# Will this change to a Trainium2 kernel pass its check?

The kernel runs 3 model parts in a row (unet, mamba780, pythia1b) on the 8 cores of one Trainium2 chip. It is written with Tile and Bass and kept as a source tree under src/, which a build step joins into one file. The check builds it, runs it in the instruction-level simulator with the race detector on, and compares the outputs with a reference. The source before the change passes.

## The change

~~~diff
--- a/src/mamba/mix.py
+++ b/src/mamba/mix.py
@@ -3,7 +3,7 @@
 from src.mamba.plan import G_O
 ALU = mybir.AluOpType
 TURN, SUM = (2, 3), (6, 7, 2)
-def turn(k, s, m, soft):
+def turn(k, s, m, soft, faded, fades):
     nc, a = k.nc, k.arena
     T, V, uc, vd, dt, half = nc.tensor, nc.vector, a["ma.uc"], a["ma.vd"], a["ma.dt"], a.half(TURN[m % 2])
     s.act.hold(T, soft[m])
@@ -11,7 +11,9 @@
         s.dve.hold(T, s.values[0])
     for i in range(3):
         ins = T.transpose(out=half[:, 128 * i : 128 * i + 128], in_=uc[:, m, 128 * i : 128 * i + 128], identity=a["ident"][:, :])
-    s.pe.hold(V, s.pe.up(ins))
+    n = s.pe.up(ins)
+    fades(m)
+    s.pe.hold(V, n)
     heads = lambda ap: ap.rearrange("p i (h e) -> p i h e", e=64)
     step = dt[:, :, 2 * m : 2 * m + 2].unsqueeze(3).to_broadcast([128, 3, 2, 64])
     src = half[:, 0:POS].rearrange("p (i c) -> p i c", i=3)
--- a/src/mamba/prep.py
+++ b/src/mamba/prep.py
@@ -30,7 +30,7 @@
         for c in range(10):
             ins = T.transpose(out=a.half(RES)[:, 32 * c : 32 * c + 32], in_=y0[2][96:128, 128 * c : 128 * c + 128], identity=ident[96:128, 96:128])
         kept = s.pe.up(ins)
-        busy(k, s, 8)
+        busy(k, s, 14)
         s.pe.hold(A, turned)
         s.pe.hold(V, turned)
         for b in (0, 1, 2, 3, 4):
--- a/src/mamba/project.py
+++ b/src/mamba/project.py
@@ -1,6 +1,5 @@
 from concourse import mybir
 from src.common.tables import EXP, SILU, SOFTPLUS, preload
-from src.common.warm import busy
 from src.mamba import decay, mix, plan, prep
 from src.mamba.config import GET, IN, POS, PUT, VAL
 ALU = mybir.AluOpType
@@ -38,8 +37,7 @@
             s.dve.hold(A, mixed[m])
             soft[m] = s.act.up(A.activation(out=uc[:, m, :], in_=acc[:, m, :], func=ACT.Silu))
         def gates(m):
-            scale(sg[:, m, :])
-            s.dve.hold(A)
+            s.dve.hold(A, zs[m])
             gated[m] = s.act.up(A.activation(out=sg[:, m, :], in_=sg[:, m, :], func=ACT.Silu))
         def links():
             s.act.hold(T, soft[GET])
@@ -49,63 +47,67 @@
                 ins = T.matmul(out, lhsT=uc[:, PUT, 128 * i : 128 * i + 128], rhs=uc[:, GET, 128 * i : POS], start=True, stop=True)
             s.pe.hold(A, s.pe.up(ins))
             s.act.up(A.copy(out=link[:, 0:384], in_=b0[:, 0:384]))
-            s.act.hold(V, s.act.up(A.copy(out=link[:, 384:768], in_=b1[:, 0:384])))
+            s.act.up(A.copy(out=link[:, 384:768], in_=b1[:, 0:384]))
+            return s.act.n
         def fades(m):
             for head in (2 * m, 2 * m + 1):
                 faded[head] = s.dve.up(V.tensor_tensor(out=fade[:, head, :], in0=fade[:, head, :], in1=link[:, :], op=ALU.mult))
         def spread(m):
             for head in (2 * m, 2 * m + 1):
                 decay.spread(k, s, head, ready, spent)
-        gated, faded = {}, {}
+        gated, faded, zs = {}, {}, []
         preload(k, SOFTPLUS)
         projected = decay.project(k, s)
         matmuls(wu, 128 * PUT)
-        matmuls(wu, 128 * GET)
         ready = decay.steps(k, s, projected)
         preload(k, EXP)
         keep = prep.scale(k, s)
         split = decay.turn(k, s, decay.sums(k, s, ready))
+        matmuls(wu, 128 * GET)
         keep()
         scale(x[:, 0, :])
+        ready = split()
+        convolve(PUT, True)
         scale(x[:, 1, :])
-        ready = split()
-        for m, sooner in ((0, PUT), (1, GET)):
-            matmuls(wu, 128 * m)
-            convolve(sooner, True)
-            spread(m)
+        matmuls(wu, 0)
+        spread(0)
+        convolve(GET, True)
+        matmuls(wu, 128)
+        spread(1)
         convolve(0)
         matmuls(wu, 256)
+        s.pe.done(wu)
         spread(2)
         convolve(1)
-        convolve(2)
-        s.pe.done(wu)
         preload(k, SILU)
         soften(PUT)
         soften(GET)
+        matmuls(wz, 0)
+        linked = links()
         soften(0)
-        matmuls(wz, 0)
-        gates(0)
+        soften(1)
+        convolve(2)
         matmuls(wz, 128)
-        links()
-        fades(0)
-        mix.turn(k, s, 0, soft)
-        gates(1)
-        soften(1)
-        mix.heads(k, s, 0, faded)
+        scale(sg[:, 0, :])
+        zs.append(freed[-1])
+        s.act.hold(V, linked)
+        mix.turn(k, s, 0, soft, faded, fades)
+        soften(2)
+        scale(sg[:, 1, :])
+        zs.append(freed[-1])
         matmuls(wz, 256)
         s.pe.done(wz, h)
-        fades(1)
-        mix.turn(k, s, 1, soft)
-        mix.gate(k, s, 0, gated)
-        soften(2)
+        mix.heads(k, s, 0, faded)
+        mix.turn(k, s, 1, soft, faded, fades)
         mix.heads(k, s, 1, faded)
-        gates(2)
-        fades(2)
-        mix.turn(k, s, 2, soft)
-        mix.gate(k, s, 1, gated)
+        mix.turn(k, s, 2, soft, faded, fades)
+        scale(sg[:, 2, :])
+        zs.append(freed[-1])
+        for m in range(VAL):
+            gates(m)
         mix.heads(k, s, 2, faded)
-        busy(k, s, 6, PROJ[0])
-        mix.gate(k, s, 2, gated)
+        for m in range(VAL):
+            mix.gate(k, s, m, gated)
         s.pe.owns(a["ma.wdt"], a["ones"], a["ones32"], a["upto"], a["eye"], a["sel"], a["mask"], a["ident"])
         s.act.owns(col)
         s.dve.owns(a["ma.na"], a["ma.per"], a["ma.rs"], a["ma.skip"], a["eye"], R, x, link, col)
--- a/src/schedule.py
+++ b/src/schedule.py
@@ -58,13 +58,14 @@
     unet.attention(k)
     pythia_setup.turn_keys(k, 1)
     warm(k, "warm4", 6)
+    gate(a["un.mixalla"])
+    pythia_load.cache(k, ins)
     unet.finish(k)
     mamba_setup.vectors(k, 7)
     pythia_setup.vectors(k, 7)
     warm(k, "warm5", 9)
     gate(a["y0.3"])
     pythia_load.attention(k, ins, ("w_q", "w_k", "w_v"))
-    pythia_load.cache(k, ins)
     pythia_load.up(k, ins)
     pythia_load.attention(k, ins, ("w_o",))
     mamba.enter(k)
~~~

## Review

The diff reorders the projection in src/mamba/project.py: convolve, matmuls, scale and gates move, and the gates now wait on values kept from freed[-1]. Which holds do matmuls, scale and convolve place, and what is freed?

~~~text
$ cat -n src/mamba/project.py | sed -n '1,80p'
1	from concourse import mybir
2	from src.common.tables import EXP, SILU, SOFTPLUS, preload
3	from src.common.warm import busy
4	from src.mamba import decay, mix, plan, prep
5	from src.mamba.config import GET, IN, POS, PUT, VAL
6	ALU = mybir.AluOpType
7	ACT = mybir.ActivationFunctionType
8	PROJ = (0, 1)
9	def run(k):
10	    nc, a = k.nc, k.arena
11	    T, A, V, col = nc.tensor, nc.scalar, nc.vector, a["ma.col"]
12	    h, wu, wz, R, x, acc, uc, sg, link, fade = (a["ma." + n] for n in ("h", "wu", "wz", "R", "x", "acc", "uc", "sg", "link", "fade"))
13	    with k.sections.open("ma.project") as s:
14	        banks, freed, mixed, soft, spent = [], [], {}, {}, []
15	        def matmuls(w, at):
16	            n = len(banks)
17	            bank = a.bank[PROJ[n % 2]]
18	            if n >= 2:
19	                s.dve.hold(T, freed[n - 2])
20	            for c in range(IN):
21	                ins = T.matmul(bank[:, 0:POS], lhsT=w[:, c, at : at + 128], rhs=h[:, c, :], start=c == 0, stop=c == IN - 1)
22	            banks.append((bank[:, 0:POS], s.pe.up(ins)))
23	        def scale(out):
24	            bank, n = banks[len(freed)]
25	            s.pe.hold(V, n)
26	            freed.append(s.dve.up(V.tensor_tensor(out=out, in0=bank, in1=R[:, :], op=ALU.mult)))
27	        def convolve(m, scaled=False):
28	            u, out, tap = x[:, len(mixed) % 2, :], acc[:, m, :], lambda j: col[:, plan.tap(m, j) : plan.tap(m, j) + 1]
29	            if not scaled:
30	                s.dve.hold(V, list(mixed.values())[-2])
31	                scale(u)
32	                s.dve.chain(V)
33	            s.dve.up(V.tensor_scalar(out=out, in0=u, scalar1=tap(3), scalar2=None, op0=ALU.mult))
34	            for back in (1, 2, 3):
35	                s.dve.chain(V)
36	                mixed[m] = s.dve.up(V.scalar_tensor_tensor(out=out[:, back:], in0=u[:, 0 : POS - back], scalar=tap(3 - back), in1=out[:, back:], op0=ALU.mult, op1=ALU.add))
37	        def soften(m):
38	            s.dve.hold(A, mixed[m])
39	            soft[m] = s.act.up(A.activation(out=uc[:, m, :], in_=acc[:, m, :], func=ACT.Silu))
40	        def gates(m):
41	            scale(sg[:, m, :])
42	            s.dve.hold(A)
43	            gated[m] = s.act.up(A.activation(out=sg[:, m, :], in_=sg[:, m, :], func=ACT.Silu))
44	        def links():
45	            s.act.hold(T, soft[GET])
46	            b0, b1 = a.bank[4], a.bank[5]
47	            s.act.hold(T, spent[-1])
48	            for i, out in enumerate((b0[:, 0:POS], b1[:, 0:256], b1[:, 256:384])):
49	                ins = T.matmul(out, lhsT=uc[:, PUT, 128 * i : 128 * i + 128], rhs=uc[:, GET, 128 * i : POS], start=True, stop=True)
50	            s.pe.hold(A, s.pe.up(ins))
51	            s.act.up(A.copy(out=link[:, 0:384], in_=b0[:, 0:384]))
52	            s.act.hold(V, s.act.up(A.copy(out=link[:, 384:768], in_=b1[:, 0:384])))
53	        def fades(m):
54	            for head in (2 * m, 2 * m + 1):
55	                faded[head] = s.dve.up(V.tensor_tensor(out=fade[:, head, :], in0=fade[:, head, :], in1=link[:, :], op=ALU.mult))
56	        def spread(m):
57	            for head in (2 * m, 2 * m + 1):
58	                decay.spread(k, s, head, ready, spent)
59	        gated, faded = {}, {}
60	        preload(k, SOFTPLUS)
61	        projected = decay.project(k, s)
62	        matmuls(wu, 128 * PUT)
63	        matmuls(wu, 128 * GET)
64	        ready = decay.steps(k, s, projected)
65	        preload(k, EXP)
66	        keep = prep.scale(k, s)
67	        split = decay.turn(k, s, decay.sums(k, s, ready))
68	        keep()
69	        scale(x[:, 0, :])
70	        scale(x[:, 1, :])
71	        ready = split()
72	        for m, sooner in ((0, PUT), (1, GET)):
73	            matmuls(wu, 128 * m)
74	            convolve(sooner, True)
75	            spread(m)
76	        convolve(0)
77	        matmuls(wu, 256)
78	        spread(2)
79	        convolve(1)
80	        convolve(2)
~~~

Bank order and freed indices printed: scale takes banks in order, matmuls n waits on freed[n-2], and convolve with scaled=True places no wait on its x slot before tensor_scalar at line 33. From line 71 and line 74: what do split, spread, steps and turn in src/mamba/decay.py wait for on the vector engine?

~~~text
$ cat -n src/mamba/decay.py | sed -n '1,80p'
1	from concourse import mybir
2	from src.mamba.config import IN, POS, SEG
3	ALU = mybir.AluOpType
4	ACT = mybir.ActivationFunctionType
5	DT, COL, ROW = 2, 3, 2
6	PAIRS = ((4, 5), (6, 7))
7	def project(k, s):
8	    a, T = k.arena, k.nc.tensor
9	    for i in range(3):
10	        for c in range(IN):
11	            ins = T.matmul(a.bank[DT][:, 6 * i : 6 * i + 6], lhsT=a["ma.h"][:, c, 128 * i : 128 * i + 128], rhs=a["ma.wdt"][:, c, :], start=c == 0, stop=c == IN - 1)
12	    return s.pe.up(ins)
13	def steps(k, s, projected):
14	    nc, a = k.nc, k.arena
15	    V, dt, dta = nc.vector, a["ma.dt"], a["ma.dta"]
16	    bank, flat = a.bank[DT], dt[:, :, :].rearrange("p i h -> p (i h)")
17	    s.pe.hold(V, projected)
18	    for i in range(3):
19	        s.dve.up(V.scalar_tensor_tensor(out=dt[:, i, :], in0=bank[:, 6 * i : 6 * i + 6], scalar=a["ma.rs"][:, i : i + 1], in1=a["ma.per"][:, 12:18], op0=ALU.mult, op1=ALU.add))
20	    s.dve.hold(nc.scalar)
21	    s.act.hold(V, s.act.up(nc.scalar.activation(out=flat, in_=flat, func=ACT.Softplus)))
22	    rate, d3 = a["ma.na"][:, :].unsqueeze(1).to_broadcast([128, 3, 6]), a["ma.d3"]
23	    s.dve.up(V.tensor_tensor(out=dta[:, :, :], in0=dt[:, :, :], in1=rate, op=ALU.mult))
24	    s.dve.chain(V)
25	    for term in range(3):
26	        ready = s.dve.up(V.tensor_copy(out=d3[:, :, 6 * term : 6 * term + 6], in_=dta[:, :, :]))
27	        s.dve.chain(V)
28	        if term < 2:
29	            s.dve.up(V.tensor_tensor(out=dta[:, :, :], in0=dta[:, :, :], in1=d3[:, :, 6 * term : 6 * term + 6], op=ALU.subtract))
30	            s.dve.chain(V)
31	    return ready
32	def sums(k, s, ready):
33	    nc, a = k.nc, k.arena
34	    T, V, d3, upto, nrun, col = nc.tensor, nc.vector, a["ma.d3"], a["upto"], a["ma.nrun"], a.bank[COL]
35	    s.dve.hold(T, ready)
36	    for i in range(3):
37	        for r in range(i + 1):
38	            for term in range(3):
39	                lhs = upto[:, :] if r == i else a["ones"][:, :]
40	                ins = T.matmul(col[:, 6 * i : 6 * i + 6], lhsT=lhs, rhs=d3[:, r, 6 * term : 6 * term + 6], start=r == 0 and term == 0, stop=r == i and term == 2)
41	    s.pe.hold(V, s.pe.up(ins))
42	    return s.dve.up(V.tensor_scalar_mul(nrun[:, :, :].rearrange("p i h -> p (i h)"), col[:, 0:18], -1.0))
43	def turn(k, s, ready):
44	    nc, a = k.nc, k.arena
45	    T, V, R3, row = nc.tensor, nc.vector, a["ma.R3"], a.bank[ROW]
46	    s.dve.hold(T, ready)
47	    for i in range(3):
48	        ins = T.transpose(out=row[0:6, 128 * i : 128 * i + 128], in_=a["ma.nrun"][:, i, :], identity=a["eye"][:, :])
49	    n = s.pe.up(ins)
50	    rest, lo, minus = a["ma.run"], a["ma.lo"], row[0:6, 0:POS]
51	    def split():
52	        s.pe.hold(V, n)
53	        s.dve.up(V.tensor_scalar_mul(R3[0:6, :], minus, -1.0))
54	        s.dve.chain(V)
55	        s.dve.up(V.scalar_tensor_tensor(out=rest[:, :], in0=minus, scalar=-1.0, in1=R3[0:6, :], op0=ALU.mult, op1=ALU.subtract))
56	        s.dve.chain(V)
57	        s.dve.up(V.tensor_copy(out=lo[:, :], in_=rest[:, :]))
58	        s.dve.chain(V)
59	        s.dve.up(V.tensor_copy(out=R3[32:38, :], in_=lo[:, :]))
60	        return s.dve.up(V.tensor_tensor(out=R3[64:70, :], in0=rest[:, :], in1=lo[:, :], op=ALU.subtract))
61	    return split
62	def spread(k, s, h, ready, spent):
63	    nc, a = k.nc, k.arena
64	    T, A, R3, sel = nc.tensor, nc.scalar, a["ma.R3"], a["sel"]
65	    s.dve.hold(T, ready)
66	    if h >= 2:
67	        s.act.hold(T, spent[h - 2])
68	    banks = [a.bank[b] for b in PAIRS[h % 2]]
69	    marks = []
70	    for i in range(3):
71	        n, out = POS - 128 * i, banks[0][:, 0:POS] if i == 0 else banks[1][:, 256 * (i - 1) : 256 * (i - 1) + POS - 128 * i]
72	        T.matmul(out, lhsT=sel[:, h, :], rhs=R3[:, 128 * i : POS], start=True, stop=False)
73	        ins = T.matmul(out[:, 0:128], lhsT=a["ident"][:, :], rhs=a["mask"][:, :], start=False, stop=True)
74	        if i != 1:
75	            marks.append(s.pe.up(ins))
76	    for i in range(3):
77	        s.pe.hold(A, marks[min(i, 1)])
78	        src = banks[0][:, 0:POS] if i == 0 else banks[1][:, 256 * (i - 1) : 256 * (i - 1) + POS - 128 * i]
79	        n = s.act.up(A.activation(out=a["ma.fade"][:, h, SEG[i] : SEG[i + 1]], in_=src, func=ACT.Exp, bias=a["ma.nrun"][:, i, h : h + 1], scale=1.0))
80	    spent.append(n)
~~~

The s.dve.hold, s.dve.chain and s.pe.up calls of src/mamba/project.py come from a section counter not yet seen. From those names: in which file are hold, up, chain, owns and done defined?

~~~text
$ grep -rnE 'def (hold|up|chain|owns|done|busy|values|half|open)\b' src
src/pythia/load.py:22:def up(k, ins):
src/common/warm.py:4:def busy(k, s, count, bank=7):
src/common/arena.py:42:    def half(self, i):
src/common/order.py:9:    def up(self, ins, by=1):
src/common/order.py:13:    def hold(self, engine, n=None):
src/common/order.py:17:    def owns(self, *tensors):
src/common/order.py:19:    def done(self, *tensors):
src/common/order.py:21:    def chain(self, engine):
src/common/order.py:38:    def open(self, name):
~~~

decay.spread holds only the tensor and scalar queues (lines 65-79), while split chains the vector engine (lines 54-58); new scale(x[:, 1, :]) runs after split, so nothing printed orders its write against convolve(GET, True)'s read. The grep placed hold and chain in src/common/order.py. What exactly do they wait for?

~~~text
$ cat -n src/common/order.py | sed -n '1,60p'
1	from contextlib import contextmanager
2	SETS = 6
3	LINES = ("pe", "act", "dve", "pool", "aux")
4	def views(tensors):
5	    return [t[:] for t in {t.name: t for t in tensors}.values()]
6	class Count:
7	    def __init__(self, tc, name):
8	        self.sem, self.n, self.tensors, self.early = tc.alloc_semaphore(name), 0, [], {}
9	    def up(self, ins, by=1):
10	        ins.then_inc(self.sem, by)
11	        self.n += by
12	        return self.n
13	    def hold(self, engine, n=None):
14	        n = self.n if n is None else n
15	        if n > 0:
16	            engine.wait_ge(self.sem, n)
17	    def owns(self, *tensors):
18	        self.tensors += tensors
19	    def done(self, *tensors):
20	        self.early.setdefault(self.n, []).extend(tensors)
21	    def chain(self, engine):
22	        self.hold(engine)
23	class Section:
24	    def __init__(self, counts):
25	        for c in counts:
26	            c.n, c.tensors, c.early = 0, [], {}
27	        self.pe, self.act, self.dve, self.pool, self.aux = counts
28	        self.rows, self.values, self.sums = [], [], []
29	    def all_own(self, *tensors):
30	        for c in (self.pe, self.act, self.dve, self.pool, self.aux):
31	            if c.n:
32	                c.owns(*tensors)
33	class Sections:
34	    def __init__(self, tc):
35	        self.tc, self.turn = tc, 0
36	        self.sets = [[Count(tc, f"{line}{i}") for line in LINES] for i in range(SETS)]
37	    @contextmanager
38	    def open(self, name):
39	        counts = self.sets[self.turn % SETS]
40	        self.turn += 1
41	        done, s, nc = {}, Section(counts), self.tc.nc
42	        with self.tc.tile_critical(name=name, done=done):
43	            yield s
44	            for c, engine in zip(counts, (nc.tensor, nc.scalar, nc.vector, nc.gpsimd)):
45	                if c.n in c.early and c.tensors:
46	                    c.hold(engine)
47	                    c.up(engine.nop())
48	            for c in counts:
49	                for n, tensors in sorted({**c.early, **({c.n: c.early.get(c.n, []) + c.tensors} if c.n else {})}.items()):
50	                    done[(c.sem, n)] = views(tensors)
~~~

The diff adds fades and faded to mix.turn, and defers gates and mix.gate; src/mamba/mix.py is the file its hunk names. Open so far: fade overwritten by fades while being read, PSUM halves reused by turn and heads, and link read by fades. Which halves and waits do turn, heads and gate use?

~~~text
$ cat -n src/mamba/mix.py | sed -n '1,70p'
1	from concourse import mybir
2	from src.mamba.config import POS, SEG, VAL
3	from src.mamba.plan import G_O
4	ALU = mybir.AluOpType
5	TURN, SUM = (2, 3), (6, 7, 2)
6	def turn(k, s, m, soft):
7	    nc, a = k.nc, k.arena
8	    T, V, uc, vd, dt, half = nc.tensor, nc.vector, a["ma.uc"], a["ma.vd"], a["ma.dt"], a.half(TURN[m % 2])
9	    s.act.hold(T, soft[m])
10	    if m == 2:
11	        s.dve.hold(T, s.values[0])
12	    for i in range(3):
13	        ins = T.transpose(out=half[:, 128 * i : 128 * i + 128], in_=uc[:, m, 128 * i : 128 * i + 128], identity=a["ident"][:, :])
14	    s.pe.hold(V, s.pe.up(ins))
15	    heads = lambda ap: ap.rearrange("p i (h e) -> p i h e", e=64)
16	    step = dt[:, :, 2 * m : 2 * m + 2].unsqueeze(3).to_broadcast([128, 3, 2, 64])
17	    src = half[:, 0:POS].rearrange("p (i c) -> p i c", i=3)
18	    s.values.append(s.dve.up(V.tensor_tensor(out=heads(vd[:, :, 128 * m : 128 * m + 128]), in0=heads(src), in1=step, op=ALU.mult)))
19	def heads(k, s, m, faded):
20	    a, T = k.arena, k.nc.tensor
21	    vd, fade = a["ma.vd"], a["ma.fade"]
22	    s.dve.hold(T, max(s.values[m], faded[2 * m + 1]))
23	    for b in (0, 1):
24	        head = 2 * m + b
25	        for i in range(3):
26	            out = a.bank[SUM[m]][64 * b : 64 * b + 64, 128 * i : POS]
27	            ins = T.matmul(out, lhsT=vd[:, i, 64 * head : 64 * head + 64], rhs=fade[:, head, SEG[i] : SEG[i + 1]], start=i == 0, stop=i == 2)
28	    s.sums.append(s.pe.up(ins))
29	def gate(k, s, m, gated):
30	    nc, a = k.nc, k.arena
31	    V, A = nc.vector, nc.scalar
32	    uc, sg, y, y2, yg, col = (a["ma." + n] for n in ("uc", "sg", "y", "y2", "yg", "col"))
33	    s.pe.hold(V, s.sums[m])
34	    s.dve.up(V.scalar_tensor_tensor(out=y2[:, m, :], in0=uc[:, m, :], scalar=a["ma.skip"][:, m : m + 1], in1=a.bank[SUM[m]][:, 0:POS], op0=ALU.mult, op1=ALU.add))
35	    s.dve.chain(V)
36	    s.act.hold(V, gated[m])
37	    n = s.dve.up(V.tensor_tensor(out=y[:, m, :], in0=y2[:, m, :], in1=sg[:, m, :], op=ALU.mult))
38	    s.dve.hold(A, n)
39	    if m < VAL - 1:
40	        s.act.up(A.activation(out=y2[:, m, :], in_=y[:, m, :], func=mybir.ActivationFunctionType.Square))
41	    else:
42	        s.dve.chain(V)
43	        s.dve.up(V.tensor_tensor(out=y2[:, m, :], in0=y[:, m, :], in1=y[:, m, :], op=ALU.mult))
44	    s.act.up(A.activation(out=yg[:, m, :], in_=y[:, m, :], func=mybir.ActivationFunctionType.Copy, scale=col[:, G_O + m : G_O + m + 1]))
~~~

The remainder of run was not within the first look at src/mamba/project.py, which ended at line 80. From line 80 on: what ordering do the old final section and the owns calls give to the tiles the change moves?

~~~text
$ cat -n src/mamba/project.py | sed -n '80,125p'
80	        convolve(2)
81	        s.pe.done(wu)
82	        preload(k, SILU)
83	        soften(PUT)
84	        soften(GET)
85	        soften(0)
86	        matmuls(wz, 0)
87	        gates(0)
88	        matmuls(wz, 128)
89	        links()
90	        fades(0)
91	        mix.turn(k, s, 0, soft)
92	        gates(1)
93	        soften(1)
94	        mix.heads(k, s, 0, faded)
95	        matmuls(wz, 256)
96	        s.pe.done(wz, h)
97	        fades(1)
98	        mix.turn(k, s, 1, soft)
99	        mix.gate(k, s, 0, gated)
100	        soften(2)
101	        mix.heads(k, s, 1, faded)
102	        gates(2)
103	        fades(2)
104	        mix.turn(k, s, 2, soft)
105	        mix.gate(k, s, 1, gated)
106	        mix.heads(k, s, 2, faded)
107	        busy(k, s, 6, PROJ[0])
108	        mix.gate(k, s, 2, gated)
109	        s.pe.owns(a["ma.wdt"], a["ones"], a["ones32"], a["upto"], a["eye"], a["sel"], a["mask"], a["ident"])
110	        s.act.owns(col)
111	        s.dve.owns(a["ma.na"], a["ma.per"], a["ma.rs"], a["ma.skip"], a["eye"], R, x, link, col)
112	        s.act.owns(link)
113	        s.all_own(acc, uc, sg, fade, *(a["ma." + n] for n in ("dt", "dta", "d3", "dg", "nrun", "R3", "run", "lo", "vd", "y", "y2", "yg")), *a.bank)
~~~

Line 33 of src/mamba/project.py may read x one instruction after its write on the same vector engine with no chain between. From that hazard: are two instructions of one engine ordered by issue, or do they need a semaphore wait between them?

~~~text
$ grep -rnE '(same[- ]engine|pipelin|race detector|race_detect|detect_race)' docs
(library or docs, not printed)
~~~

The result showed that docs/trainium-docs/engines/02-vector-engine.md treats same-engine read-after-write at line 325 and held instructions from line 333. A hold waits for a count, and chain for the whole count so far. For scale(x[:, 1, :]) then tensor_scalar: which pair counts as ordered without a wait, and when is an instruction held?

~~~text
$ cat -n docs/trainium-docs/engines/02-vector-engine.md | sed -n '311,370p'
(library or docs, not printed)
~~~

By line 325 of the page, under the default relaxed ordering and with no semaphore between two consecutive vector instructions, the pipeline flush is not enough for the second to read what the first wrote; its model of held instructions goes by start quadrants. Hazards: x[1] read unordered; cache loads issued earlier under gate un.mixalla; PROJ banks and freed order, which lines 15-26 of src/mamba/project.py cover. From the src/schedule.py hunk: what precedes the moved cache call, and which gate does it sit behind?

~~~text
$ cat -n src/schedule.py | sed -n '28,85p'
28	    consts.build(k)
29	    unet_setup.pads(k)
30	    pythia_setup.blank(k)
31	    unet_load.vectors(k, ins)
32	    unet_load.columns(k, ins)
33	    mamba_load.vectors(k, ins)
34	    unet.enter(k)
35	    pythia_load.vectors(k, ins)
36	    gate(a["un.H0b1"])
37	    unet_load.conv(k, ins, "un.w2", "unet_w_c2")
38	    unet_load.attention(k, ins)
39	    consts.scan(k)
40	    unet_setup.spread(k, 7, 0, 3)
41	    warm(k, "warm1", 8)
42	    unet.conv1(k)
43	    gate(a["un.H1b1"])
44	    pythia_load.keys(k, ins, 0)
45	    pythia_load.keys(k, ins, 1)
46	    unet_load.output(k, ins)
47	    mamba_load.steps(k, ins)
48	    unet_setup.columns(k)
49	    unet_setup.spread(k, 6, 3, 4)
50	    warm(k, "warm2", 6)
51	    unet.conv2(k)
52	    pythia_setup.turn_keys(k, 0)
53	    unet_setup.cut(k)
54	    warm(k, "warm3", 2)
55	    gate(a["un.H0b1"])
56	    mamba_load.inputs(k, ins)
57	    mamba_load.outputs(k, ins)
58	    unet.attention(k)
59	    pythia_setup.turn_keys(k, 1)
60	    warm(k, "warm4", 6)
61	    unet.finish(k)
62	    mamba_setup.vectors(k, 7)
63	    pythia_setup.vectors(k, 7)
64	    warm(k, "warm5", 9)
65	    gate(a["y0.3"])
66	    pythia_load.attention(k, ins, ("w_q", "w_k", "w_v"))
67	    pythia_load.cache(k, ins)
68	    pythia_load.up(k, ins)
69	    pythia_load.attention(k, ins, ("w_o",))
70	    mamba.enter(k)
71	    mamba.body(k)
72	    pythia_load.down(k, ins, 0)
73	    pythia_load.down(k, ins, 1)
74	    mamba.share(k)
75	    mamba.reduce(k)
76	    tc.no_sync_barrier()
77	    unet.store(k, outs)
78	    pythia.enter(k, lambda s, part: busy(k, s, (3, 8)[part]))
79	    pythia.project(k)
80	    mamba.rows_out(k)
81	    pythia.attention(k)
82	    pythia.outputs(k)
83	    warm(k, "warm6", 18)
84	    mamba.store(k, outs)
85	    pythia.store(k, outs)
~~~

Line 67 of src/schedule.py places cache after gate(a["y0.3"]); the diff moves it before unet.finish under gate(a["un.mixalla"]). From those names: where are the gate, un.mixalla and the tiles that pythia_load.cache fills placed?

~~~text
$ grep -rnE 'mixalla|def gate|def cache|"cache|py\.(kc|vc|k_cache|v_cache|cache|ck|cv)|y0\.3|"un\.mix' src
src/mamba/mix.py:29:def gate(k, s, m, gated):
src/mamba/project.py:40:        def gates(m):
src/pythia/load.py:13:def cache(k, ins):
src/schedule.py:65:    gate(a["y0.3"])
src/unet/layer.py:23:    third, slots = a["un.mixall3"][:, :, :].rearrange("p g (h n) -> p (g h) n", h=2), "R p n -> S p R n"
src/unet/layer.py:24:    pair = lambda t: (a[f"un.mixall{t}"][:, :, :], a[f"un.mixs{t}"][:, :], slots, None)
src/unet/layer.py:25:    gather(tc, pair("a"), pair("b"), (third, a["un.mixs3"][:, :], slots, None), pair("c"))
src/unet/plan.py:28:        ("un.mixalla", [128, 8, 256], BF16), ("un.mixallb", [128, 8, 128], BF16), ("un.mixallc", [128, 8, 128], BF16), *((f"un.y0s{i}", [128, 160], BF16) for i in range(4)),
src/unet/plan.py:37:        ("un.pT", [128, 3, POS], BF16), ("un.mix", [128, 4, 192], BF16),
src/unet/plan.py:38:        ("un.mixsa", [128, 256], BF16), ("un.mixsb", [128, 128], BF16), ("un.mixsc", [128, 128], BF16), ("un.mixs3", [64, 256], BF16),
src/unet/plan.py:39:        ("un.mixall3", [64, 4, POS], BF16),
src/unet/attend.py:75:        after = {3: (a["un.mixsa"], pair, (0, 1)), 5: (a["un.mixsb"], pair, (2,)), 7: (a["un.mixs3"], third, (0, 1)), 9: (a["un.mixsc"], pair, (3,))}
src/unet/out.py:6:    every, mixall3, wo, wo3 = [a["un.mixall" + t] for t in "aabc"], a["un.mixall3"], a["un.wo"], a["un.wo3"]
~~~

The grep showed un.mixalla declared at src/unet/plan.py line 28 and gathered at src/unet/layer.py lines 23-25, and cache at src/pythia/load.py line 13; it did not show cache's own placement or where the schedule's gate is defined. From line 13: which tiles does cache use?

~~~text
$ cat -n src/pythia/load.py | sed -n '1,45p'
1	from src.pythia.config import B, EARLY, UP
2	from src.pythia.plan import VECTORS, at
3	def vectors(k, ins):
4	    a, rows, turn = k.arena, k.arena["py.rows"], k.arena["py.turn"]
5	    todo = [(rows, rows[at(n)[0] : at(n)[1], :], ins["pythia1b_" + n][:].rearrange("(t p) -> t p", p=128)) for n, _ in VECTORS]
6	    for i, n in enumerate(("cos", "sin")):
7	        col = ins["pythia1b_" + n][:, :].rearrange("o n -> n o")
8	        todo += [(turn, turn[32 * b : 32 * b + 32, i : i + 1], col) for b in (0, 1)]
9	    k.stream.group("py.vec", todo, k.nc.scalar)
10	def keys(k, ins, half):
11	    raw, at = k.arena[f"py.raw{half}"], B // 2 * half
12	    k.stream.load("py.raw", [(raw, raw[:, :, :], ins["pythia1b_k_past"][at : at + B // 2, 0, :, :].rearrange("b s e -> s b e"))])
13	def cache(k, ins):
14	    v = k.arena["py.v"]
15	    k.stream.load("py.v", [(v, v[:, :, :], ins["pythia1b_v_past"][:, 0, :, :].rearrange("b s e -> s b e"))])
16	def attention(k, ins, names):
17	    a = k.arena
18	    tiles = lambda n: ins["pythia1b_" + n][:, :].rearrange("(t p) n -> p t n", p=128)
19	    for n in names:
20	        w = a["py." + n.replace("_", "")]
21	        k.stream.load("py." + n, [(w, w[:, :, :], tiles(n))])
22	def up(k, ins):
23	    w = k.arena["py.wup"]
24	    k.stream.load("py.wup", [(w, w[:, :, :], ins["pythia1b_w_up"][:, :].rearrange("(t p) n -> p t n", p=128))])
25	def down(k, ins, part):
26	    w, rows = k.arena[f"py.wdown{part}"], ins["pythia1b_w_down"][:, :].rearrange("(t p) n -> p t n", p=128)
27	    k.stream.load("py.wdown", [(w, w[:, :, :], rows[:, slice(EARLY, UP) if part else slice(0, EARLY), :])])
~~~

Lines 13-15 of src/pythia/load.py showed cache loads tile py.v through k.stream.load, but not its queue, waits or place. From those names and the gate in the diff: where is py.v declared, which arena slot precedes it, and what is gate?

~~~text
$ grep -rnE '"py\.v"|gate =|gate\(|def load|class Stream|ma\.x"|"ma\.link"|py\.wq"|"un\.wo"' src
src/mamba/mix.py:29:def gate(k, s, m, gated):
src/mamba/project.py:99:        mix.gate(k, s, 0, gated)
src/mamba/project.py:105:        mix.gate(k, s, 1, gated)
src/mamba/project.py:108:        mix.gate(k, s, 2, gated)
src/mamba/plan.py:15:    at = a.pack("u", 32768, ("ma.junk", [128, 1280], BF16), ("ma.dg", [128, 3, 128], F32), ("ma.R", [128, POS], F32), ("ma.x", [128, 2, POS], F32))
src/mamba/plan.py:17:    at = a.pack("u", at, ("ma.uc", [128, VAL + 2, POS], BF16), ("ma.sg", [128, VAL, POS], BF16), ("ma.vd", [128, 3, MINE], BF16), ("ma.link", [128, 768], BF16))
src/pythia/plan.py:13:    a.pack("kv", 0, ("py.keys", [128, PART, B, PAST], BF16), ("py.v", [128, B, HEAD], BF16))
src/pythia/attend.py:10:    q, key, keys, v = a["py.q"], a["py.k"], a["py.keys"], a["py.v"]
src/pythia/load.py:14:    v = k.arena["py.v"]
src/pythia/load.py:15:    k.stream.load("py.v", [(v, v[:, :, :], ins["pythia1b_v_past"][:, 0, :, :].rearrange("b s e -> s b e"))])
src/pythia/qkv.py:16:        s.pe.hold(A, project(a["py.wq"], Q))
src/pythia/qkv.py:37:        s.pe.owns(ha, a["py.wq"], a["py.wk"], a["py.wv"], rope)
src/schedule.py:24:    a, gate = k.arena, k.stream.after
src/schedule.py:36:    gate(a["un.H0b1"])
src/schedule.py:43:    gate(a["un.H1b1"])
src/schedule.py:55:    gate(a["un.H0b1"])
src/schedule.py:65:    gate(a["y0.3"])
src/common/stream.py:3:class Stream:
src/common/stream.py:5:        self.tc, self.nc, self.turn, self.gate = tc, tc.nc, 0, None
src/common/stream.py:8:        self.gate = tensor
src/common/stream.py:12:        self.gate = None
src/common/stream.py:14:    def load(self, name, rows):
src/unet/plan.py:17:        ("un.wo", [128, 8, 160], BF16), ("un.wo3", [64, 4, 160], BF16),
src/unet/load.py:37:    wo, wo3 = a["un.wo"], a["un.wo3"]
src/unet/load.py:38:    st.group("un.wo", [(wo, wo[:, h::2, :], rows[STEP * h : STEP * h + 128, :, :]) for h in (0, 1)])
src/unet/out.py:6:    every, mixall3, wo, wo3 = [a["un.mixall" + t] for t in "aabc"], a["un.mixall3"], a["un.wo"], a["un.wo3"]
src/build.py:158:def load(name):
~~~

The last result placed py.v in pack kv behind py.keys at src/pythia/plan.py line 13; it showed gate is k.stream.after, but not the body of load or kv's other occupants, so that hazard stays open. Does the check on the changed kernel report the x[1] read?

## Verdict

1. The change moves scale(x[:, 1, :]) from before split() to after convolve(PUT, True), delays gates and mix.gate, makes links return a count, and moves the py.v load.
2. Before: split chained the vector engine (decay.py 54, 56, 58) after both scales. Chain waits on the whole count (order.py 13-16, 21-22), so convolve(GET, True) read a finished x[1].
3. Now: the three chains of convolve(PUT, True) (project.py 34-35) precede scale(x1). Then matmuls(wu, 0) holds the tensor queue (line 19), and spread(0) holds tensor and scalar queues (decay.py 65, 77). convolve(GET, True) skips lines 30-32, so line 33 reads x[1] with no vector wait after its write. By line 325 of the vector-engine page, under the default relaxed ordering and with no semaphore between, the pipeline flush is not enough for such a read by the next vector instruction. The first chain comes after this read.
4. PROJ banks: matmuls n waits on freed[n-2]; wz takes n = 5, 6, 7 and needs freed[3], [4], [5], from convolve(1), convolve(2) and scale(sg0), each issued earlier. Closed, no cycle there.
5. link: V holds linked before fades(0); that count follows the spreads' scalar writes to fade. heads waits on the later of values and faded (mix.py 22). Closed.
6. gates hold zs[m]; gate holds gated[m] (mix.py 36). Closed.
7. Open: py.v under gate un.mixalla, since the stream's body and kv's neighbours were not read; the longer busy in prep likewise. Both likely harmless.
8. Step 3 weighs most: a race on ma.x.

Forecast: data race.

## The check

~~~text
tile_stack_unet_mamba780_pythia1b.py: 43 modules, 1760 lines
E   concourse.bass_interp.WorkerRaceCondition: Worker process crashed during simulation: 1 (exit code 1), 2 (exit code 1), 3 (exit code 1), 4 (exit code 1), 5 (exit code 1), 6 (exit code 1), 7 (exit code 1), 8 (exit code 1)
E   Worker 1 raised bass_rust.RaceCondition: Single-core race (core 0)
E   READ(timed_kernel/ma_x_212) without proper synchronization with prior op WRITE(timed_kernel/ma_x_212) which is DVE instruction #169, but this READ is only synchronized with DVE instructions through #167.
E   Prior Instruction I-1957 : DVE TensorTensor wait:S[pe2]>=8 out=[dt.float32@timed_kernel/ma_x_212_set+384:[[768, 128], [1, 384]]] in=[dt.float32@bank1_set:[[512, 128], [1, 384]], dt.float32@timed_kernel/ma_R_211_set:[[384, 128], [1, 384]]] op=AluOpType.mult  update:S[dve2]++1 layer=timed_kernel
E   Current Instruction I-1997 : DVE TensorScalarPtr out=[dt.float32@timed_kernel/ma_acc_213_set+1536:[[1920, 128], [1, 384]]] in=[dt.float32@timed_kernel/ma_x_212_set+384:[[768, 128], [1, 384]], dt.float32@timed_kernel/ma_col_204_set+34:[[35, 128], [1, 1]]] op0=AluOpType.mult reverse0=False op1=AluOpType.bypass reverse1=False apply_transpose=False is_tensor_scalar_addr=False is_scalar_tensor_tensor=False is_tensor_tensor_scan=False negate_second_output=False  update:S[dve2]++1 layer=timed_kernel
E   Prior WRITE AP: PhysicalAccessPattern(ap=[[768, 128], [1, 384]], offset=384, dtype=dt.float32, dynamic_ap_info=None, memref='timed_kernel/ma_x_212', memsetref='timed_kernel/ma_x_212_set', shape_register=None, bass_ap=None)
E   Current READ AP: PhysicalAccessPattern(ap=[[768, 128], [1, 384]], offset=384, dtype=dt.float32, dynamic_ap_info=None, memref='timed_kernel/ma_x_212', memsetref='timed_kernel/ma_x_212_set', shape_register=None, bass_ap=None)
E   Shadow view of prior WRITE:1295
E   Shadow view of current READ:1295
E   Prior Instruction Traceback:
E     File "test_sim_stack_unet_mamba780_pythia1b.py", line 1161, in test_tile_stack_unet_mamba780_pythia1b
E       _rtest()
E     File "test_sim_stack_unet_mamba780_pythia1b.py", line 867, in test_tile_stack_unet_mamba780_pythia1b
E       _ret = tile_stack_unet_mamba780_pythia1b_kernel(tc, ins, outs)
E     File "src/main.py:16, in tile_stack_unet_mamba780_pythia1b_kernel
E       schedule__run(tc, ins, outs)
E     File "src/schedule.py:72, in schedule__run
E       mamba_layer__body(k)
E     File "src/mamba/layer.py:9, in mamba_layer__body
E       mamba_project__run(k)
E     File "src/mamba/project.py:71, in mamba_project__run
E       scale(x[:, 1, :])
E     File "src/mamba/project.py:25, in scale
E       freed.append(s.dve.up(V.tensor_tensor(out=out, in0=bank, in1=R[:, :], op=mamba_project__ALU.mult)))
E   Current Instruction Traceback:
E     File "test_sim_stack_unet_mamba780_pythia1b.py", line 1161, in test_tile_stack_unet_mamba780_pythia1b
E       _rtest()
E     File "test_sim_stack_unet_mamba780_pythia1b.py", line 867, in test_tile_stack_unet_mamba780_pythia1b
E       _ret = tile_stack_unet_mamba780_pythia1b_kernel(tc, ins, outs)
E     File "src/main.py:16, in tile_stack_unet_mamba780_pythia1b_kernel
E       schedule__run(tc, ins, outs)
E     File "src/schedule.py:72, in schedule__run
E       mamba_layer__body(k)
E     File "src/mamba/layer.py:9, in mamba_layer__body
E       mamba_project__run(k)
E     File "src/mamba/project.py:74, in mamba_project__run
E       convolve(mamba_config__GET, True)
E     File "src/mamba/project.py:32, in convolve
E       s.dve.up(V.tensor_scalar(out=out, in0=u, scalar1=tap(3), scalar2=None, op0=mamba_project__ALU.mult))
E   caused by RuntimeError: in instruction I-1997: OpDebugInfo(OpDebugInfoData { op_name: None, tensorizer_id: None, filename: Some("tile_stack_unet_mamba780_pythia1b.py"), lineno: Some(537), bass_funcname: Some("mamba_project__run.<locals>.convolve"), kernel_name: Some("test_tile_stack_unet_mamba780_pythia1b:timed_kernel"), 
E   (The other workers' errors are in this exception's `raised`, and on stderr.)
1 failed
~~~

## Finding the cause

The check did report it: at lines 71 and 74 the read of ma.x is synchronized through DVE instruction 167, while the write is 169. Which text in convolve must change so that both scaled and unscaled readers wait?

~~~text
$ cat -n src/mamba/project.py | sed -n '22,82p'
22	        def scale(out):
23	            bank, n = banks[len(freed)]
24	            s.pe.hold(V, n)
25	            freed.append(s.dve.up(V.tensor_tensor(out=out, in0=bank, in1=R[:, :], op=ALU.mult)))
26	        def convolve(m, scaled=False):
27	            u, out, tap = x[:, len(mixed) % 2, :], acc[:, m, :], lambda j: col[:, plan.tap(m, j) : plan.tap(m, j) + 1]
28	            if not scaled:
29	                s.dve.hold(V, list(mixed.values())[-2])
30	                scale(u)
31	                s.dve.chain(V)
32	            s.dve.up(V.tensor_scalar(out=out, in0=u, scalar1=tap(3), scalar2=None, op0=ALU.mult))
33	            for back in (1, 2, 3):
34	                s.dve.chain(V)
35	                mixed[m] = s.dve.up(V.scalar_tensor_tensor(out=out[:, back:], in0=u[:, 0 : POS - back], scalar=tap(3 - back), in1=out[:, back:], op0=ALU.mult, op1=ALU.add))
36	        def soften(m):
37	            s.dve.hold(A, mixed[m])
38	            soft[m] = s.act.up(A.activation(out=uc[:, m, :], in_=acc[:, m, :], func=ACT.Silu))
39	        def gates(m):
40	            s.dve.hold(A, zs[m])
41	            gated[m] = s.act.up(A.activation(out=sg[:, m, :], in_=sg[:, m, :], func=ACT.Silu))
42	        def links():
43	            s.act.hold(T, soft[GET])
44	            b0, b1 = a.bank[4], a.bank[5]
45	            s.act.hold(T, spent[-1])
46	            for i, out in enumerate((b0[:, 0:POS], b1[:, 0:256], b1[:, 256:384])):
47	                ins = T.matmul(out, lhsT=uc[:, PUT, 128 * i : 128 * i + 128], rhs=uc[:, GET, 128 * i : POS], start=True, stop=True)
48	            s.pe.hold(A, s.pe.up(ins))
49	            s.act.up(A.copy(out=link[:, 0:384], in_=b0[:, 0:384]))
50	            s.act.up(A.copy(out=link[:, 384:768], in_=b1[:, 0:384]))
51	            return s.act.n
52	        def fades(m):
53	            for head in (2 * m, 2 * m + 1):
54	                faded[head] = s.dve.up(V.tensor_tensor(out=fade[:, head, :], in0=fade[:, head, :], in1=link[:, :], op=ALU.mult))
55	        def spread(m):
56	            for head in (2 * m, 2 * m + 1):
57	                decay.spread(k, s, head, ready, spent)
58	        gated, faded, zs = {}, {}, []
59	        preload(k, SOFTPLUS)
60	        projected = decay.project(k, s)
61	        matmuls(wu, 128 * PUT)
62	        ready = decay.steps(k, s, projected)
63	        preload(k, EXP)
64	        keep = prep.scale(k, s)
65	        split = decay.turn(k, s, decay.sums(k, s, ready))
66	        matmuls(wu, 128 * GET)
67	        keep()
68	        scale(x[:, 0, :])
69	        ready = split()
70	        convolve(PUT, True)
71	        scale(x[:, 1, :])
72	        matmuls(wu, 0)
73	        spread(0)
74	        convolve(GET, True)
75	        matmuls(wu, 128)
76	        spread(1)
77	        convolve(0)
78	        matmuls(wu, 256)
79	        s.pe.done(wu)
80	        spread(2)
81	        convolve(1)
82	        preload(k, SILU)
~~~

Lines 28-32 answer it: the chain at line 31 stands inside the branch for unscaled calls, so the scaled call at line 74 reaches tensor_scalar with no wait. Unscaled calls keep the same sequence if that chain leaves the branch. Does one chain for both kinds of call clear the race on ma.x?

The race detector names ma.x: the write of its second half at offset 384, by scale(x[:, 1, :]) at src/mamba/project.py line 71, is DVE instruction 169, and the read by tensor_scalar at line 32, called from convolve(GET, True) at line 74, is synchronized through 167 only. Scaled calls skip the chain at line 31. The old order ran both scales before split, whose chains at src/mamba/decay.py lines 54, 56 and 58 covered them. The change moved scale(x[:, 1, :]) behind split and behind the chains of convolve(PUT, True). Between lines 71 and 74, matmuls(wu, 0) and spread(0) hold only the tensor and scalar queues, so the vector engine waits for nothing between write and read.

~~~diff
--- a/src/mamba/project.py
+++ b/src/mamba/project.py
@@ -28,7 +28,7 @@
             if not scaled:
                 s.dve.hold(V, list(mixed.values())[-2])
                 scale(u)
-                s.dve.chain(V)
+            s.dve.chain(V)
             s.dve.up(V.tensor_scalar(out=out, in0=u, scalar1=tap(3), scalar2=None, op0=ALU.mult))
             for back in (1, 2, 3):
                 s.dve.chain(V)
~~~

The race on ma.x should disappear, because every convolve now waits for the whole vector count before tensor_scalar reads its slot. The check likely passes; the earlier py.v load under un.mixalla and the longer busy in prep remain not closed by lines read, though the build accepted them.

~~~text
tile_stack_unet_mamba780_pythia1b.py: 43 modules, 1760 lines
Relative error of output 0 in the simulator: 3.511e-03
Relative error of output 1 in the simulator: 5.477e-03
Relative error of output 2 in the simulator: 5.969e-03
1 passed
~~~

## Why

In src/mamba/project.py the change moves scale(x[:, 1, :]) behind split() and convolve(PUT, True). The vector engine then writes the second half of ma.x and reads it in tensor_scalar of convolve(GET, True) with no vector wait between: scaled calls skip the chain at line 31, and matmuls(wu, 0) and spread(0) hold the tensor and scalar queues. The run raised RaceCondition: the write is DVE instruction 169, the read is synchronized through 167. Moving that chain out of the branch was the single edit, and the check passed, so the runs isolate this cause.

For this write and read of x[:, 1, :] on one engine, what held had a vector wait covering the write before the read (split's chains before the change, convolve's chain in the version that passed); what failed had none.

Read before the verdict: src/mamba/project.py:1-80, src/mamba/decay.py:1-80, src/common/order.py:1-60, src/mamba/mix.py:1-70, src/mamba/project.py:80-125, docs/trainium-docs/engines/02-vector-engine.md:311-370, src/schedule.py:28-85, src/pythia/load.py:1-45.
